# Will this change to a Trainium2 kernel pass its check?

The kernel runs 3 model parts in a row (swinl, fnetl, tinyllama) on the 8 cores of one Trainium2 chip. It is written with Tile and Bass and kept as a source tree under src/, which a build step joins into one file. The check builds it, runs it in the instruction-level simulator with the race detector on, and compares the outputs with a reference. The source before the change passes.

## The change

~~~diff
--- a/src/schedule.py
+++ b/src/schedule.py
@@ -132,7 +132,6 @@
     for i in range(3):
         for n in range(2):
             mlp.down(k, "d", i, n, (1, 6, 7)[(2 * i + n) % 3], (k.act, k.dve)[n])
-    mlp.send_parts(k, "d", k.at["xT2"])
     gate_up.fold(k, 1)
     fnetl_mlp.up(k, "xT2", (4, 5, 0, 1))
     tokens.add(k, "yf", 0, 2, 2)
@@ -145,7 +144,7 @@
     for a in range(2):
         tokens.low_part(k, a)
     tokens.begin_second(k, 2, 3, 6)
-    mlp.send_parts(k, "e", k.at["red2_2"])
+    mlp.send_parts(k, k.at["red2_2"])
     tokens.add(k, "red2_", 2, 3, 6)
     tokens.second_statistics(k, 2, 3, 6, tokens.nothing, lambda: mlp.critical_rows(k, 0, 0), lambda: mlp.critical_rows(k, 1, 1))
     tokens.second(k, 2, 3, 6)
@@ -176,17 +175,16 @@
     gate_up.matmuls(k, (6, 7), (1,))
     gate_up.silu(k, 1)
     gate_up.transpose(k, 0, 1)
+    tokens.begin_second(k, 0, 2, 2)
+    tokens.add(k, "red2_", 0, 2, 2)
     down.residual(k, (0, 1, 2))
-    down.first_half(k, (0, 1, 2))
+    tokens.second_statistics(k, 0, 2, 2, tokens.nothing, lambda: down.first_half(k, (0, 1)), lambda: down.first_half(k, (2,)))
     gate_up.transpose(k, 1, 4)
     down.residual(k, (3,))
     down.first_half(k, (3,))
     down.second_half(k)
-    tokens.begin_second(k, 0, 2, 2)
-    tokens.add(k, "red2_", 0, 2, 2)
-    tokens.second_statistics(k, 0, 2, 2)
     tokens.second(k, 0, 2, 2)
+    tokens.send_rows(k, (2, 3))
     k.rank = k.nc.sync.partition_id()
     down.sums(k)
-    tokens.send_rows(k, (6, 7))
 
--- a/src/swinl/mlp.py
+++ b/src/swinl/mlp.py
@@ -51,13 +51,12 @@
         if j % 2:
             dst, src = (t[name][:, j - 1 : j + 1, :].rearrange("p k r -> p (k r)") for name in ("redc", "partc"))
             k.exchange.send(f"redc{j // 2}", dst, src, done[-2:], rearrange="R (S b) f -> S (R b) f")
-def send_parts(k, batch, *after):
-    lo, hi = BATCHES[batch]
-    k.exchange.send("red5" + batch, k.t["red5"][:, lo:hi], k.t["part5"][:, lo:hi], *(k.at[f"part5_{g}"] for g in range(lo, hi)), *after, rearrange="R (S b) g c -> S (R b) g c")
+def send_parts(k, *after):
+    k.exchange.send("red5", k.t["red5"][:], k.t["part5"][:], *(k.at[f"part5_{g}"] for g in range(5)), *after, rearrange="R (S b) g c -> S (R b) g c")
 def finish(k, b0, *after):
     nc, t = k.nc, k.t
     k.take(b0, b0 + 1)
-    k.pe.wait(k.at["red5d"], k.at["red5e"], k.at["consts"])
+    k.pe.wait(k.at["red5"], k.at["consts"])
     for n in range(2):
         c, out = slice(384 * n, 384 * n + 384), k.arena.bank(b0 + n)[:80, :384]
         for g in range(5):
--- a/src/swinl/plan.py
+++ b/src/swinl/plan.py
@@ -43,10 +43,10 @@
     ("partc", "w_l3", 51968, [128, 6, 384], BF16),
     ("redc", "w_l3", 56576, [128, 6, 384], BF16),
     ("h2deg", "w_in", 0, [128, 8, 480], BF16),
+    ("red5", "w_in", 0, [128, 5, 768], BF16),
     ("hidd", "w_in", 7680, [128, 3, 3, 128], BF16),
     ("part5", "w_in", 9984, [128, 5, 768], BF16),
     ("hide", "x2", 21856, [128, 3, 2, 128], BF16),
-    ("red5", "out", 0, [128, 5, 768], BF16),
     ("x1c", "w_o", 0, [128, 768], BF16),
 ]
 
--- a/src/tinyllama/gate_up.py
+++ b/src/tinyllama/gate_up.py
@@ -2,24 +2,25 @@
 from src.tinyllama.config import CHUNKS
 BANKS = ((0, 1), (4, 5))
 def fold(k, *tiles):
-    nc, t = k.nc, k.t
+    nc, w, g = k.nc, k.t["w_gu"], k.t["g_col"]
     for kt in tiles:
-        for name in ("w_gate", "w_up3"):
-            w, g = t[name], t["g_col"]
-            k.act.wait(k.at[f"{name}{kt}"], k.at["g_col"])
-            k.dve.wait(k.act.mark(nc.scalar.activation(w[:, 8 + kt, :], w[:, 8 + kt, :], ACT.Identity, scale=g[:, 8 + kt : 9 + kt])), k.at[f"{name}{kt}"], k.at["g_col"])
-            k.at[f"{name}_sum{kt}"] = k.dve.mark(nc.vector.scalar_tensor_tensor(out=w[:, kt, :], in0=w[:, kt, :], scalar=g[:, kt : kt + 1], in1=w[:, 8 + kt, :], op0=OP.mult, op1=OP.add))
+        lo, hi, ready = w[:, :, kt, :], w[:, :, 8 + kt, :], (k.at[f"w_gate{kt}"], k.at[f"w_up{kt}"], k.at["g_col"])
+        k.act.wait(*ready)
+        scaled = k.act.mark(nc.scalar.activation(hi, hi, ACT.Identity, scale=g[:, 8 + kt : 9 + kt]))
+        k.dve.wait(*ready)
+        k.dve.wait(k.dve.mark(nc.vector.tensor_scalar_mul(lo, lo, g[:, kt : kt + 1])), scaled)
+        k.at[f"w_gu{kt}"] = k.dve.mark(nc.vector.tensor_tensor(out=lo, in0=lo, in1=hi, op=OP.add))
 def matmuls(k, tiles, chunks=(0, 1)):
     nc, t = k.nc, k.t
     for c in chunks:
         if tiles[0] == 0:
             k.take(*BANKS[c])
     for kt in tiles:
-        k.pe.wait(k.at[f"zT{kt}"], k.at[f"w_gate_sum{kt}"], k.at[f"w_up3_sum{kt}"])
+        k.pe.wait(k.at[f"zT{kt}"], k.at[f"w_gu{kt}"])
         for c in chunks:
             lo, hi = CHUNKS[c]
-            for b, w in zip(BANKS[c], ("w_gate", "w_up3")):
-                inst = nc.tensor.matmul(k.arena.bank(b)[:, : hi - lo], lhsT=t["zT"][:, kt, :], rhs=t[w][:, kt, lo:hi], start=kt == 0, stop=kt == 7)
+            for i, b in enumerate(BANKS[c]):
+                inst = nc.tensor.matmul(k.arena.bank(b)[:, : hi - lo], lhsT=t["zT"][:, kt, :], rhs=t["w_gu"][:, i, kt, lo:hi], start=kt == 0, stop=kt == 7)
             if kt == 7:
                 k.at[f"gu{c}"] = k.pe.mark(inst)
 def silu(k, c):
--- a/src/tinyllama/loads.py
+++ b/src/tinyllama/loads.py
@@ -5,11 +5,11 @@
         out.append((f"w_dn3_{i}", t["w_dn3"][:, lo:hi, :], tiled(src[128 * lo : 128 * hi, :])))
     return out + [("w_dn3_3", t["w_dn3"][:64, 5, :], src[640:, :])]
 def stream_gate_up(k):
-    t, ins, out = k.t, k.ins, []
+    w, out = k.t["w_gu"][:].rearrange("p i (s k) n -> p i s k n", s=2), []
     for kt in range(8):
-        for name, src in (("w_gate", "tinyllama_w_gate"), ("w_up3", "tinyllama_w_up")):
-            both = ins[src].rearrange("(s k p) n -> p s k n", s=2, p=128)
-            out.append((f"{name}{kt}", t[name][:].rearrange("p (s k) n -> p s k n", s=2)[:, :, kt, :], both[:, :, kt, :]))
+        for i, name in enumerate(("gate", "up")):
+            src = k.ins["tinyllama_w_" + name].rearrange("(s k p) n -> p s k n", s=2, p=128)
+            out.append((f"w_{name}{kt}", w[:, i, :, kt, :], src[:, :, kt, :]))
     return out
 def small(k):
     k.at["g_rows"] = k.sp_side.load([(k.t["g_rows"][:], k.ins["tinyllama_g_m"].rearrange("(k c) -> k c", c=128))])
--- a/src/tinyllama/plan.py
+++ b/src/tinyllama/plan.py
@@ -1,7 +1,6 @@
 from src.common.types import BF16, F32
 PLAN = [
-    ("w_gate", "w_l3", 0, [128, 16, 704], BF16),
-    ("w_up3", "w_l3", 22528, [128, 16, 704], BF16),
+    ("w_gu", "w_l3", 0, [128, 2, 16, 704], BF16),
     ("w_dn3", "w_l3", 45056, [128, 6, 2048], BF16),
     ("g_rows", "const", 7168, [16, 128], BF16),
     ("g_col", "const", 7424, [128, 16], F32),
~~~

## Review

The diff moves red5 from region "out" to w_in at offset 0, where h2deg is placed, and merges two sends of red5 into one. It also joins the tiles of the gate and up weights into one, w_gu. The question from the schedule hunks: in which order do the users of h2deg, part5 and red5, the folds and the second-statistics calls stand?

~~~text
$ cat -n src/schedule.py | sed -n '112,191p'
112	        fourier.add(k, i)
113	    warm(k, 2, 0, hot(k))
114	    fourier.send_rows(k)
115	    fourier.positions(k, 2, 1, 7, k.act)
116	    warm(k, 2, 0, hot(k))
117	    fourier.channels(k, 2, 0, both)
118	    fourier.send(k, 2)
119	    fourier.positions(k, 0, 2, 2, k.dve)
120	    tokens.begin_first(k, 2, 3, 6)
121	    for a in range(2):
122	        fourier.channels(k, a, (4, 0)[a], both)
123	        fourier.send(k, a)
124	    tokens.add(k, "yf", 2, 3, 6)
125	    tokens.first(k, 2, 3, 6, tokens.nothing, tokens.nothing, lambda: tokens.begin_first(k, 0, 2, 2))
126	    k.stream.pieces(3, k.at["yf2"])
127	    tokens.send_transposed(k, "xT2", "x1hi", "xT2", 2, 3, 7, k.dve)
128	    tokens.low_part(k, 2)
129	    k.stream.pieces(6, k.at["xT2_sent"])
130	    mlp.up(k, "e", (4, 5, 0))
131	    gate_up.fold(k, 0)
132	    for i in range(3):
133	        for n in range(2):
134	            mlp.down(k, "d", i, n, (1, 6, 7)[(2 * i + n) % 3], (k.act, k.dve)[n])
135	    mlp.send_parts(k, "d", k.at["xT2"])
136	    gate_up.fold(k, 1)
137	    fnetl_mlp.up(k, "xT2", (4, 5, 0, 1))
138	    tokens.add(k, "yf", 0, 2, 2)
139	    fnetl_mlp.down(k, 2, 2, 4, both)
140	    fnetl_mlp.send(k, 2)
141	    tokens.first(k, 0, 2, 2, tokens.nothing, tokens.nothing, lambda: [mlp.down(k, "e", 0, n, n, k.act) for n in range(2)])
142	    mlp.down(k, "e", 1, 0, 0, k.act)
143	    tokens.send_transposed(k, "xT01", "x1hi", "xT01", 0, 2, 7, k.dve)
144	    mlp.down(k, "e", 1, 1, 1, k.act)
145	    for a in range(2):
146	        tokens.low_part(k, a)
147	    tokens.begin_second(k, 2, 3, 6)
148	    mlp.send_parts(k, "e", k.at["red2_2"])
149	    tokens.add(k, "red2_", 2, 3, 6)
150	    tokens.second_statistics(k, 2, 3, 6, tokens.nothing, lambda: mlp.critical_rows(k, 0, 0), lambda: mlp.critical_rows(k, 1, 1))
151	    tokens.second(k, 2, 3, 6)
152	    warm(k, 2, 7, hot(k))
153	    tokens.send_transposed(k, "z", "y1o", "xT2", 2, 3, 7, k.dve)
154	    k.stream.until("w_dn3_3", k.at["z_sent"])
155	    inputs.squares(k)
156	    inputs.scale(k, 6)
157	    gate_up.fold(k, 2)
158	    fnetl_mlp.up(k, "xT01", (2, 3))
159	def tinyllama(k):
160	    inputs.sort(k)
161	    for a in range(2):
162	        gate_up.fold(k, 3 + a)
163	        gate_up.matmuls(k, (a,))
164	        for n in range(2):
165	            fnetl_mlp.down_half(k, a, 0, n, 6 + n)
166	        fnetl_mlp.send(k, a, k.at["z"])
167	    mlp.finish(k, 2, k.at["y0c0"], k.at["y0c1"])
168	    mlp.send_rows(k)
169	    gate_up.fold(k, 5)
170	    gate_up.matmuls(k, (2, 3))
171	    inputs.rows(k, 7)
172	    gate_up.fold(k, 6, 7)
173	    gate_up.matmuls(k, (4, 5))
174	    gate_up.matmuls(k, (6, 7), (0,))
175	    gate_up.silu(k, 0)
176	    gate_up.matmuls(k, (6, 7), (1,))
177	    gate_up.silu(k, 1)
178	    gate_up.transpose(k, 0, 1)
179	    down.residual(k, (0, 1, 2))
180	    down.first_half(k, (0, 1, 2))
181	    gate_up.transpose(k, 1, 4)
182	    down.residual(k, (3,))
183	    down.first_half(k, (3,))
184	    down.second_half(k)
185	    tokens.begin_second(k, 0, 2, 2)
186	    tokens.add(k, "red2_", 0, 2, 2)
187	    tokens.second_statistics(k, 0, 2, 2)
188	    tokens.second(k, 0, 2, 2)
189	    k.rank = k.nc.sync.partition_id()
190	    down.sums(k)
191	    tokens.send_rows(k, (6, 7))
~~~

Lines 130 to 148 put mlp.up "e" and the mlp.down steps "d" and "e" before the send, and the send of "e" follows red2_2. Next, from the diff's mlp.py hunk: which engines write and read h2deg, hidd, part5 and red5, and which marks do they set?

~~~text
$ cat -n src/swinl/mlp.py | sed -n '1,80p'
1	from src.common.gather import to_rank0
2	from src.common.lanes import copy
3	from src.common.types import ACT, OP
4	from src.swinl.config import BATCHES, HIDDEN_TILES
5	from src.swinl.ln_in import col
6	from src.swinl.ln_mid import normalized
7	def up(k, batch, banks):
8	    nc, t = k.nc, k.t
9	    lo, hi = BATCHES[batch]
10	    h, w = normalized(k, batch, True), t["w_up1"][:].rearrange("p k (c m) -> p k m c", m=HIDDEN_TILES)
11	    k.pe.wait(k.at["w_up1"], k.at["h2cg" if batch == "c" else "h2deg"])
12	    for m in range(HIDDEN_TILES):
13	        k.take(banks[m])
14	        out = k.arena.bank(banks[m])[:, : 128 * (hi - lo)]
15	        for kt in range(6):
16	            inst = nc.tensor.matmul(out, lhsT=w[:, kt, m, :], rhs=h[:, :, kt, :], start=kt == 0, stop=kt == 5)
17	        gelu(k, batch, m, out, k.pe.mark(inst), banks[m])
18	def gelu(k, batch, m, out, ready, bank):
19	    blocks = BATCHES[batch][1] - BATCHES[batch][0]
20	    k.act.wait(ready)
21	    dst = k.t["hid" + batch][:, m].rearrange("p a (r b) -> p r a b", b=16)
22	    src = out.rearrange("p (r a b) -> p r a b", a=blocks, b=16)
23	    k.at[f"hid{batch}{m}"] = k.act.mark(k.nc.scalar.activation(dst, src, ACT.Gelu_apprx_tanh, bias=col(k, "b_up", m)))
24	    k.give([k.at[f"hid{batch}{m}"]], bank)
25	def down(k, batch, i, n, bank, lane, *after):
26	    nc, t = k.nc, k.t
27	    g, c = BATCHES[batch][0] + i, slice(384 * n, 384 * n + 384)
28	    k.pe.wait(k.at["w_dn1"], *(k.at[f"hid{batch}{m}"] for m in range(HIDDEN_TILES)))
29	    k.take(bank)
30	    out = k.arena.bank(bank)[:, :384]
31	    for m in range(HIDDEN_TILES):
32	        inst = nc.tensor.matmul(out, lhsT=t["hid" + batch][:, m, i, :], rhs=t["w_dn1"][:, m, c], start=m == 0, stop=m == 2)
33	    lane.wait(k.pe.mark(inst), *after)
34	    done = copy(k, lane, t["part5"][:, g, c], out)
35	    k.give([done], bank)
36	    k.at.setdefault(f"part5_{g}", []).append(done)
37	def down_channels(k, banks):
38	    nc, t = k.nc, k.t
39	    k.pe.wait(k.at["w_dn1"], *(k.at[f"hidc{m}"] for m in range(HIDDEN_TILES)))
40	    done = []
41	    for j in range(6):
42	        b = banks[j % len(banks)]
43	        k.take(b)
44	        out = k.arena.bank(b)[:, :384]
45	        for m in range(HIDDEN_TILES):
46	            inst = nc.tensor.matmul(out, lhsT=t["w_dn1"][:, m, 128 * j : 128 * j + 128], rhs=t["hidc"][:, m].rearrange("p a r -> p (a r)"), start=m == 0, stop=m == 2)
47	        lane = (k.dve, k.act)[j % 2]
48	        lane.wait(k.pe.mark(inst))
49	        done.append(copy(k, lane, t["partc"][:, j, :], out))
50	        k.give(done[-1:], b)
51	        if j % 2:
52	            dst, src = (t[name][:, j - 1 : j + 1, :].rearrange("p k r -> p (k r)") for name in ("redc", "partc"))
53	            k.exchange.send(f"redc{j // 2}", dst, src, done[-2:], rearrange="R (S b) f -> S (R b) f")
54	def send_parts(k, batch, *after):
55	    lo, hi = BATCHES[batch]
56	    k.exchange.send("red5" + batch, k.t["red5"][:, lo:hi], k.t["part5"][:, lo:hi], *(k.at[f"part5_{g}"] for g in range(lo, hi)), *after, rearrange="R (S b) g c -> S (R b) g c")
57	def finish(k, b0, *after):
58	    nc, t = k.nc, k.t
59	    k.take(b0, b0 + 1)
60	    k.pe.wait(k.at["red5d"], k.at["red5e"], k.at["consts"])
61	    for n in range(2):
62	        c, out = slice(384 * n, 384 * n + 384), k.arena.bank(b0 + n)[:80, :384]
63	        for g in range(5):
64	            at = 128 - 16 * g
65	            inst = nc.tensor.matmul(out, lhsT=t["wsel"][:, at : at + 80], rhs=t["red5"][:, g, c], start=g == 0, stop=g == 4)
66	        k.dve.wait(k.pe.mark(inst), k.at["x1b"], *after)
67	        k.at[f"y0_{n}"] = k.dve.mark(nc.vector.tensor_tensor(out=t["y0"][:80, c], in0=out, in1=t["x1"][:80, c], op=OP.add))
68	        k.give([k.at[f"y0_{n}"]], b0 + n)
69	def critical_rows(k, n, bank):
70	    nc, t = k.nc, k.t
71	    k.take(bank)
72	    k.pe.wait(k.at["xrow"], k.at["consts"])
73	    out = k.arena.bank(bank)[:, :384]
74	    for a in range(3):
75	        at = 128 - 16 * (5 + a)
76	        x = t["xrow"][:, a].rearrange("b r (j c) -> b j r c", c=16)[:, 3 * n : 3 * n + 3]
77	        inst = nc.tensor.matmul(out, lhsT=t["wsel"][:16, at : at + 128], rhs=x, start=a == 0, stop=a == 2)
78	    k.act.wait(k.pe.mark(inst))
79	    k.at[f"y0c{n}"] = copy(k, k.act, t["y0"][64:128, 384 * n : 384 * n + 384], out[64:128, :])
80	    k.give([k.at[f"y0c{n}"]], bank)
~~~

The mlp.py lines show pe reading h2deg only through normalized(); part5 is copied by act or dve; finish reads red5 on pe at line 65. Both batches of hidden are read by down. Next, from the diff's plan hunk: which tiles are placed in regions w_in, out and w_l3, at which offsets, and does any other tile share bytes with red5 or w_gu?

~~~text
$ grep -rnE '"(w_in|out|w_l3)"|w_gate|w_up3|w_gu' src
src/swinl/plan.py:4:    ("w_q", "w_in", 0, [128, 6, 384], BF16),
src/swinl/plan.py:5:    ("w_k", "w_in", 4608, [128, 6, 384], BF16),
src/swinl/plan.py:6:    ("w_v", "w_in", 9216, [128, 6, 384], BF16),
src/swinl/plan.py:7:    ("vtab", "w_in", 13824, [128, 3, 480], BF16),
src/swinl/plan.py:22:    ("xw", "w_in", 16704, [128, 2, 768], BF16),
src/swinl/plan.py:23:    ("p", "w_in", 19776, [128, 2, 4, 256], BF16),
src/swinl/plan.py:24:    ("xn", "w_l3", 0, [128, 2, 768], BF16),
src/swinl/plan.py:25:    ("hT", "w_l3", 3072, [128, 6, 256], BF16),
src/swinl/plan.py:26:    ("qT", "w_l3", 6144, [128, 3, 256], BF16),
src/swinl/plan.py:27:    ("kT", "w_l3", 7680, [128, 3, 256], BF16),
src/swinl/plan.py:28:    ("v", "w_l3", 9216, [128, 2, 12, 33], BF16),
src/swinl/plan.py:29:    ("pT", "w_l3", 25088, [128, 4, 8, 128], BF16),
src/swinl/plan.py:30:    ("mix", "w_l3", 14912, [128, 3, 2, 128], BF16),
src/swinl/plan.py:31:    ("mix_got", "w_l3", 17984, [128, 3, 2, 128], BF16),
src/swinl/plan.py:32:    ("mixT", "w_l3", 19520, [128, 2, 3, 4, 32], BF16),
src/swinl/plan.py:33:    ("x_own", "w_l3", 33280, [128, 768], BF16),
src/swinl/plan.py:34:    ("x_got", "w_l3", 21056, [128, 768], BF16),
src/swinl/plan.py:35:    ("b_v", "w_l3", 24128, [1, 384], BF16),
src/swinl/plan.py:41:    ("h2cg", "w_l3", 45056, [128, 8, 6, 48], BF16),
src/swinl/plan.py:42:    ("hidc", "w_l3", 49664, [128, 3, 3, 128], BF16),
src/swinl/plan.py:43:    ("partc", "w_l3", 51968, [128, 6, 384], BF16),
src/swinl/plan.py:44:    ("redc", "w_l3", 56576, [128, 6, 384], BF16),
src/swinl/plan.py:45:    ("h2deg", "w_in", 0, [128, 8, 480], BF16),
src/swinl/plan.py:46:    ("hidd", "w_in", 7680, [128, 3, 3, 128], BF16),
src/swinl/plan.py:47:    ("part5", "w_in", 9984, [128, 5, 768], BF16),
src/swinl/plan.py:49:    ("red5", "out", 0, [128, 5, 768], BF16),
src/common/arena.py:4:    "w_in": 24576,
src/common/arena.py:9:    "w_l3": 69632,
src/common/arena.py:10:    "out": 13312,
src/tinyllama/plan.py:3:    ("w_gate", "w_l3", 0, [128, 16, 704], BF16),
src/tinyllama/plan.py:4:    ("w_up3", "w_l3", 22528, [128, 16, 704], BF16),
src/tinyllama/plan.py:5:    ("w_dn3", "w_l3", 45056, [128, 6, 2048], BF16),
src/tinyllama/plan.py:15:    ("hidT3", "w_in", 4608, [128, 6, 128], BF16),
src/tinyllama/plan.py:17:    ("y2", "w_in", 21248, [48, 512], BF16),
src/tinyllama/plan.py:20:    ("y2g", "out", 9216, [128, 4, 512], BF16),
src/tinyllama/loads.py:10:        for name, src in (("w_gate", "tinyllama_w_gate"), ("w_up3", "tinyllama_w_up")):
src/tinyllama/gate_up.py:7:        for name in ("w_gate", "w_up3"):
src/tinyllama/gate_up.py:18:        k.pe.wait(k.at[f"zT{kt}"], k.at[f"w_gate_sum{kt}"], k.at[f"w_up3_sum{kt}"])
src/tinyllama/gate_up.py:21:            for b, w in zip(BANKS[c], ("w_gate", "w_up3")):
src/fnetl/plan.py:23:    ("x1f", "w_in", 19200, [128, 3, 128], F32),
(44 lines in all)
~~~

That grep showed hidT3 of src/tinyllama/plan.py line 15 at w_in 4608, inside red5's new bytes 0 to 7680 (5 times 768 times 2), and y2 at w_in 21248; four of 44 lines stayed unshown, so the list is incomplete. What are the full tiles and regions of this plan, with their places, around hidT3?

~~~text
$ cat -n src/tinyllama/plan.py | sed -n '1,30p'
1	from src.common.types import BF16, F32
2	PLAN = [
3	    ("w_gate", "w_l3", 0, [128, 16, 704], BF16),
4	    ("w_up3", "w_l3", 22528, [128, 16, 704], BF16),
5	    ("w_dn3", "w_l3", 45056, [128, 6, 2048], BF16),
6	    ("g_rows", "const", 7168, [16, 128], BF16),
7	    ("g_col", "const", 7424, [128, 16], F32),
8	    ("ms", "const", 7488, [128, 8], F32),
9	    ("rms_own", "w_dft", 32320, [128, 2], F32),
10	    ("rms", "w_dft", 32352, [128, 2], F32),
11	    ("square", "w_dft", 32384, [128, 128], BF16),
12	    ("zT", "w_dft", 17408, [128, 8, 128], BF16),
13	    ("th", "w_dft", 4096, [128, 704], F32),
14	    ("hid3", "w_dft", 6912, [128, 704], BF16),
15	    ("hidT3", "w_in", 4608, [128, 6, 128], BF16),
16	    ("part3", "x2", 23392, [128, 2048], BF16),
17	    ("y2", "w_in", 21248, [48, 512], BF16),
18	    ("gated", "w_dft", 8704, [128, 704], F32),
19	    ("red3", "x2", 17760, [96, 2048], BF16),
20	    ("y2g", "out", 9216, [128, 4, 512], BF16),
21	]
~~~

The tinyllama plan gave hidT3 at w_in 4608 to 6144 (6 times 128 times 2) and y2 as its two tiles in w_in. The earlier region list stopped in src/fnetl/plan.py at line 23 with x1f in w_in at 19200. Which further FNet tiles lie in w_in, in w_l3 or in w_dft, and which ones touch bytes 0 to 7680 of w_in?

~~~text
$ cat -n src/fnetl/plan.py | sed -n '1,45p'
1	from src.common.types import BF16, F32
2	PLAN = [
3	    ("cs", "w_dft", 0, [128, 2, 1024], BF16),
4	    ("tT", "w_dft", 4096, [128, 3, 2, 384], BF16),
5	    ("t_rows", "w_dft", 8704, [128, 2, 3, 384], BF16),
6	    ("rows2", "x2", 14848, [8, 5, 128], BF16),
7	    ("w_up2", "w_mlp2", 0, [128, 8, 512], BF16),
8	    ("w_dn2", "w_mlp2", 8192, [128, 4, 1024], BF16),
9	    ("gains", "x2", 13824, [128, 4, 128], BF16),
10	    ("b_up2b", "const", 5280, [128, 4], BF16),
11	    ("b_up2", "const", 5312, [128, 4], F32),
12	    ("x1o", "w_dft", 30528, [128, 3, 96], BF16),
13	    ("xs", "w_dft", 29184, [128, 3, 128], BF16),
14	    ("pq", "w_dft", 27648, [128, 2, 384], BF16),
15	    ("xrow", "x2", 7680, [16, 3, 8, 128], BF16),
16	    ("part2", "w_o", 0, [128, 3, 1024], BF16),
17	    ("red2", "w_dft", 13312, [128, 3, 1024], BF16),
18	    ("x1hi", "w_o", 6144, [128, 3, 128], BF16),
19	    ("x1lo", "w_o", 6912, [128, 3, 128], BF16),
20	    ("y1o", "w_o", 7680, [128, 3, 128], BF16),
21	    ("st3", "w_dft", 32128, [128, 3, 6], F32),
22	    ("mv3", "w_dft", 32224, [128, 3, 8], F32),
23	    ("x1f", "w_in", 19200, [128, 3, 128], F32),
24	    ("y1row", "w_in", 22272, [48, 1024], BF16),
25	    ("hid2", "w_dft", 8704, [128, 4, 3, 128], BF16),
26	    ("t1", "w_dft", 11776, [128, 3, 128], F32),
27	    ("xTo", "w_dft", 31104, [128, 3, 128], BF16),
28	    ("xT01", "w_dft", 19456, [128, 8, 2, 128], BF16),
29	    ("xT2", "w_dft", 23552, [128, 8, 128], BF16),
30	    ("y1g", "out", 3072, [128, 2, 1024], BF16),
31	    ("z_rows", "out", 7168, [128, 1024], BF16),
32	]
~~~

The FNet plan lists x1f and y1row in w_in, both from byte 19200 up, so its tiles miss bytes 0 to 7680. The remaining later overlap seen is hidT3. From the diff's gate_up hunk and the transpose calls in the schedule: when is hidT3 written relative to red5's pe reads, and does in-place fold of w_gu keep its waits and banks?

~~~text
$ cat -n src/tinyllama/gate_up.py | sed -n '1,60p'
1	from src.common.types import ACT, BF16, OP
2	from src.tinyllama.config import CHUNKS
3	BANKS = ((0, 1), (4, 5))
4	def fold(k, *tiles):
5	    nc, t = k.nc, k.t
6	    for kt in tiles:
7	        for name in ("w_gate", "w_up3"):
8	            w, g = t[name], t["g_col"]
9	            k.act.wait(k.at[f"{name}{kt}"], k.at["g_col"])
10	            k.dve.wait(k.act.mark(nc.scalar.activation(w[:, 8 + kt, :], w[:, 8 + kt, :], ACT.Identity, scale=g[:, 8 + kt : 9 + kt])), k.at[f"{name}{kt}"], k.at["g_col"])
11	            k.at[f"{name}_sum{kt}"] = k.dve.mark(nc.vector.scalar_tensor_tensor(out=w[:, kt, :], in0=w[:, kt, :], scalar=g[:, kt : kt + 1], in1=w[:, 8 + kt, :], op0=OP.mult, op1=OP.add))
12	def matmuls(k, tiles, chunks=(0, 1)):
13	    nc, t = k.nc, k.t
14	    for c in chunks:
15	        if tiles[0] == 0:
16	            k.take(*BANKS[c])
17	    for kt in tiles:
18	        k.pe.wait(k.at[f"zT{kt}"], k.at[f"w_gate_sum{kt}"], k.at[f"w_up3_sum{kt}"])
19	        for c in chunks:
20	            lo, hi = CHUNKS[c]
21	            for b, w in zip(BANKS[c], ("w_gate", "w_up3")):
22	                inst = nc.tensor.matmul(k.arena.bank(b)[:, : hi - lo], lhsT=t["zT"][:, kt, :], rhs=t[w][:, kt, lo:hi], start=kt == 0, stop=kt == 7)
23	            if kt == 7:
24	                k.at[f"gu{c}"] = k.pe.mark(inst)
25	def silu(k, c):
26	    nc, t = k.nc, k.t
27	    lo, hi = CHUNKS[c]
28	    g, u = (k.arena.bank(b)[:, : hi - lo] for b in BANKS[c])
29	    th, gated = t["th"][:, lo:hi], t["gated"][:, lo:hi]
30	    k.act.wait(k.at[f"gu{c}"], k.at["rms"])
31	    k.dve.wait(k.act.mark(nc.scalar.activation(th, g, ACT.Tanh, scale=t["rms"][:, 0:1])), k.at["rms"])
32	    k.dve.then(nc.vector.scalar_tensor_tensor(out=gated, in0=th, scalar=1.0, in1=g, op0=OP.add, op1=OP.mult))
33	    k.at[f"hid3_{c}"] = k.dve.mark(nc.vector.scalar_tensor_tensor(out=t["hid3"][:, lo:hi], in0=u, scalar=t["rms"][:, 1:2], in1=gated, op0=OP.mult, op1=OP.mult))
34	    k.give([k.at[f"hid3_{c}"]], *BANKS[c])
35	def transpose(k, c, b):
36	    nc, t = k.nc, k.t
37	    lo, hi = CHUNKS[c]
38	    k.take(b)
39	    k.pe.wait(k.at[f"hid3_{c}"])
40	    pt = k.arena.bank(b, dtype=BF16)[:, :384].rearrange("p (k c) -> p k c", c=128)
41	    for j in range(3):
42	        at = lo + 128 * j
43	        w = min(128, hi - at)
44	        inst = nc.tensor.transpose(pt[:w, j, :], t["hid3"][:, at : at + w], t["ident"][:])
45	    k.act.wait(k.pe.mark(inst))
46	    if c == 0:
47	        done = k.act.mark(nc.scalar.copy(t["hidT3"][:, :3, :], pt))
48	    else:
49	        nc.scalar.copy(t["hidT3"][:, 3:5, :], pt[:, :2, :])
50	        done = k.act.mark(nc.scalar.copy(t["hidT3"][:64, 5, :], pt[:64, 2, :]))
51	    k.at[f"hidT3_{c}"] = done
52	    k.give([done], b)
~~~

The gate_up lines show hidT3 copied by act after transposes on pe, the engine that reads red5 at finish. The new fold waits on k.at names w_up plus kt, and mlp.up waits on k.at w_up1 at line 11, a name the new stream also uses. Where are w_up1, w_up2, the stream and its pieces set, awaited and stopped?

~~~text
$ grep -rnE 'w_up|stream|class .*Stream|def (pieces|until|add)\b|h2deg|hidT3|second_statistics' src
src/swinl/mlp.py:10:    h, w = normalized(k, batch, True), t["w_up1"][:].rearrange("p k (c m) -> p k m c", m=HIDDEN_TILES)
src/swinl/mlp.py:11:    k.pe.wait(k.at["w_up1"], k.at["h2cg" if batch == "c" else "h2deg"])
src/swinl/plan.py:9:    ("w_up1", "w_mlp1", 0, [128, 6, 384], BF16),
src/swinl/plan.py:45:    ("h2deg", "w_in", 0, [128, 8, 480], BF16),
src/swinl/loads.py:7:def stream(k):
src/swinl/loads.py:12:def stream_out(k):
src/swinl/loads.py:14:def stream_mlp(k):
src/swinl/loads.py:16:    return [("w_up1", t["w_up1"][:], runs(ins["swinl_w_up"])), ("w_dn1", t["w_dn1"][:], runs(ins["swinl_w_down"]))]
src/swinl/oproj.py:7:def add(k, m):
src/schedule.py:32:def hot(k, name="w_up1"):
src/schedule.py:37:        swinl_loads.stream(k),
src/schedule.py:38:        swinl_loads.stream_out(k),
src/schedule.py:39:        swinl_loads.stream_mlp(k),
src/schedule.py:40:        fnetl_loads.stream_tables(k),
src/schedule.py:41:        fnetl_loads.stream(k),
src/schedule.py:42:        tiny_loads.stream_gate_up(k),
src/schedule.py:43:        tiny_loads.stream_down(k),
src/schedule.py:45:        k.stream.add(loads)
src/schedule.py:48:    k.stream.until("w_v")
src/schedule.py:50:    k.stream.until("w_dn1")
src/schedule.py:54:    k.stream.until("sin_t")
src/schedule.py:77:    k.stream.pieces(3, k.at["mix_got2_sent"], k.at["x_got_sent"])
src/schedule.py:100:    k.stream.pieces(2, k.at["h2cg"], k.at["x1_1"], *(k.at[f"mix_got{m}_sent"] for m in range(3)))
src/schedule.py:101:    k.pe.wait(k.at["w_up1"])
src/schedule.py:110:    k.stream.pieces(2, k.at["redc2_sent"])
src/schedule.py:126:    k.stream.pieces(3, k.at["yf2"])
src/schedule.py:129:    k.stream.pieces(6, k.at["xT2_sent"])
src/schedule.py:150:    tokens.second_statistics(k, 2, 3, 6, tokens.nothing, lambda: mlp.critical_rows(k, 0, 0), lambda: mlp.critical_rows(k, 1, 1))
src/schedule.py:154:    k.stream.until("w_dn3_3", k.at["z_sent"])
src/schedule.py:187:    tokens.second_statistics(k, 0, 2, 2)
src/common/stream.py:4:class Stream:
src/common/stream.py:8:    def add(self, loads):
src/common/stream.py:18:    def until(self, last, *after):
src/common/stream.py:22:    def pieces(self, n, *after):
src/common/kernel.py:4:from src.common.stream import Side, Stream
src/common/kernel.py:14:        self.stream, self.exchange = Stream(self), Exchange(self)
src/tinyllama/down.py:15:        inst = nc.tensor.matmul(k.arena.bank(BANKS[n]), lhsT=t["hidT3"][:w, m, :], rhs=t["w_dn3"][:w, m, 512 * n : 512 * n + 512], start=False, stop=m == HID_TILES - 1)
src/tinyllama/down.py:18:    k.pe.wait(k.at["hidT3_0"], k.at["w_dn3_0"], k.at["w_dn3_1"])
src/tinyllama/down.py:23:    k.pe.wait(k.at["hidT3_1"], *(k.at[f"w_dn3_{i}"] for i in range(4)))
src/tinyllama/plan.py:4:    ("w_up3", "w_l3", 22528, [128, 16, 704], BF16),
(63 lines in all)
~~~

The grep put w_up1 in swinl/loads.py line 16 and in hot() at schedule.py line 32, with awaits at mlp.py line 11 and schedule.py line 101; 23 of 63 lines were unshown, so the uses of w_up2 remain open. How does src/common/stream.py key k.at, and does a second load of the same name overwrite the mark or its semaphore?

~~~text
$ cat -n src/common/stream.py | sed -n '1,50p'
1	RING = 4
2	HEAD = 10
3	PIECE = 4096
4	class Stream:
5	    def __init__(self, k):
6	        self.k, self.n, self.queue, self.begun = k, 0, [], []
7	        self.ring = [k.tc.alloc_semaphore(f"load_{i}") for i in range(RING + HEAD)]
8	    def add(self, loads):
9	        for name, dst, src in loads:
10	            rows = dst.shape[1] if len(dst.shape) == 3 else 1
11	            step = rows
12	            while step > 1 and 2 * step * dst.shape[-1] > PIECE:
13	                step = -(-step // 2)
14	            for lo in range(0, rows, step):
15	                hi = min(lo + step, rows)
16	                part = (dst, src) if rows == 1 else (dst[:, lo:hi, :], src[:, lo:hi, :])
17	                self.queue.append((name if hi == rows else None, *part))
18	    def until(self, last, *after):
19	        self.k.sp.wait(*after)
20	        while self.issue() != last:
21	            pass
22	    def pieces(self, n, *after):
23	        self.k.sp.wait(*after)
24	        for _ in range(n):
25	            self.issue()
26	    def issue(self):
27	        k = self.k
28	        name, dst, src = self.queue.pop(0)
29	        i, turn = (RING + self.n, 0) if self.n < HEAD else ((self.n - HEAD) % RING, (self.n - HEAD) // RING)
30	        self.n += 1
31	        if turn:
32	            k.sp.wait((self.ring[i], 16 * turn))
33	        k.nc.sync.dma_start(out=dst, in_=src).then_inc(self.ring[i], 16)
34	        self.begun.append((self.ring[i], 16 * (turn + 1)))
35	        if name:
36	            k.at[name], self.begun = self.begun, []
37	        return name
38	class Side:
39	    def __init__(self, k, lane, name):
40	        self.k, self.lane, self.name, self.n = k, lane, name, 0
41	    def load(self, parts, *after):
42	        sem = self.k.tc.alloc_semaphore(f"{self.name}_{self.n}")
43	        self.n += 1
44	        self.lane.wait(*after)
45	        for dst, src in parts:
46	            self.lane.e.dma_start(out=dst, in_=src).then_inc(sem, 16)
47	        return sem, 16 * len(parts)
~~~

Stream.issue keys k.at by plain name, so the later w_up1 and w_up2 loads replace the earlier marks. From the fifteenth issue on, sp first waits for the load four issues back on the ring; the semaphores of the first ten issues are not reused. Next, from the moved tinyllama lines: which banks do down.residual, first_half, second_half and sums take and give?

~~~text
$ cat -n src/tinyllama/down.py | sed -n '1,60p'
1	from src.common.lanes import copy
2	from src.tinyllama.config import HID_TILES
3	BANKS = (6, 7, 0, 1)
4	SUMS = (4, 5)
5	def residual(k, chunks):
6	    t = k.t
7	    k.take(*(BANKS[n] for n in chunks))
8	    k.pe.wait(k.at["z_rows"], k.at["eighth"])
9	    for n in chunks:
10	        k.nc.tensor.matmul(k.arena.bank(BANKS[n]), lhsT=t["eighth"][:], rhs=t["z_rows"][:, 512 * (n % 2) : 512 * (n % 2) + 512], start=True, stop=False)
11	def part(k, n, tiles):
12	    nc, t = k.nc, k.t
13	    for m in tiles:
14	        w = 64 if m == HID_TILES - 1 else 128
15	        inst = nc.tensor.matmul(k.arena.bank(BANKS[n]), lhsT=t["hidT3"][:w, m, :], rhs=t["w_dn3"][:w, m, 512 * n : 512 * n + 512], start=False, stop=m == HID_TILES - 1)
16	    return inst
17	def first_half(k, chunks):
18	    k.pe.wait(k.at["hidT3_0"], k.at["w_dn3_0"], k.at["w_dn3_1"])
19	    for n in chunks:
20	        part(k, n, range(3))
21	def second_half(k):
22	    t = k.t
23	    k.pe.wait(k.at["hidT3_1"], *(k.at[f"w_dn3_{i}"] for i in range(4)))
24	    for n in range(4):
25	        m = k.pe.mark(part(k, n, range(3, HID_TILES)))
26	        lane, c = (k.dve, k.act)[n % 2], slice(512 * n, 512 * n + 512)
27	        lane.wait(m)
28	        bank = k.arena.bank(BANKS[n])
29	        done = copy(k, lane, t["part3"][:, c], bank)
30	        k.give([done], BANKS[n])
31	        k.exchange.send(f"red3_{n}", t["red3"][:, c], t["part3"][32:, c], done, rearrange="R (S b) f -> S (R b) f")
32	def sums(k):
33	    nc, t = k.nc, k.t
34	    k.take(*SUMS)
35	    halves, done = [k.arena.bank(b)[:48, :256] for b in SUMS], []
36	    for n in range(4):
37	        k.pe.wait(k.at[f"red3_{n}"])
38	        for i, y in enumerate(halves):
39	            at = 512 * n + 256 * i
40	            inst = nc.tensor.matmul(y, lhsT=t["wsel12"][:, 36 - 12 * n : 84 - 12 * n], rhs=t["red3"][:, at : at + 256], start=n == 0, stop=n == 3)
41	            if n == 3:
42	                done.append(k.pe.mark(inst))
43	    for i, lane in enumerate((k.dve, k.act)):
44	        lane.wait(done[i])
45	        done[i] = copy(k, lane, t["y2"][:, 256 * i : 256 * i + 256], halves[i])
46	        k.give([done[i]], SUMS[i])
47	    k.exchange.send("y2g", t["y2g"][32:], t["y2"][:], done, repeat="R (n b) f -> S (R b) n f", sizes={"n": 4})
~~~

The down lines show BANKS 6, 7, 0, 1 taken in residual and given in second_half, and SUMS 4 and 5. The diff moves tokens.begin_second and add ahead of down.residual, second_statistics to between residual and the second transpose, and send_rows ahead of k.rank; tokens.second stays after down.second_half. How does src/fnetl/tokens.py place their banks, tiles and waits?

~~~text
$ cat -n src/fnetl/tokens.py | sed -n '1,80p'
1	from src.common import norm
2	from src.common.lanes import copy
3	from src.common.types import BF16, OP
4	def window(k, h):
5	    return k.t["wsel"][:, 128 - 16 * h : 256 - 16 * h]
6	def columns(k, lo, hi, bank):
7	    n, ap = hi - lo, k.arena.bank(bank)
8	    return ap[:, : 128 * n], ap[:, 128 * n : 130 * n], ap[:, 130 * n : 131 * n]
9	def eps(k, lo, hi, bank):
10	    k.nc.tensor.matmul(columns(k, lo, hi, bank)[1], lhsT=k.t["ones_f"][:], rhs=k.t["eps_row"][:, : 2 * (hi - lo)], start=False, stop=False, skip_group_check=True)
11	def begin_first(k, lo, hi, bank):
12	    nc, t = k.nc, k.t
13	    k.take(bank)
14	    k.pe.wait(k.at["xrow"], k.at["consts"], k.at["mean8"], k.at["eps_row"])
15	    x = t["xrow"][:, lo:hi].rearrange("b a r (j c) -> b j a r c", c=16)
16	    for h in range(8):
17	        nc.tensor.matmul(columns(k, lo, hi, bank)[0], lhsT=window(k, h)[:16], rhs=x[:, h], start=h == 0, stop=False, skip_group_check=True)
18	    eps(k, lo, hi, bank)
19	def begin_second(k, lo, hi, bank):
20	    nc, t = k.nc, k.t
21	    k.take(bank)
22	    k.pe.wait(k.at["rows2"], *(k.at[f"{name}{a}"] for name in ("x1hi", "x1lo") for a in range(lo, hi)))
23	    v = columns(k, lo, hi, bank)[0]
24	    nc.tensor.matmul(v, lhsT=t["blk8"][:], rhs=t["rows2"][:, 4, :].unsqueeze(1).to_broadcast([8, hi - lo, 128]), start=True, stop=False, skip_group_check=True)
25	    for name in ("x1hi", "x1lo"):
26	        nc.tensor.matmul(v, lhsT=t["ident"][:], rhs=t[name][:, lo:hi, :], start=False, stop=False, skip_group_check=True)
27	    eps(k, lo, hi, bank)
28	def add(k, name, lo, hi, bank):
29	    nc, t = k.nc, k.t
30	    k.pe.wait(*(k.at[f"{name}{a}"] for a in range(lo, hi)))
31	    for h in range(8):
32	        inst = nc.tensor.matmul(columns(k, lo, hi, bank)[0], lhsT=window(k, h), rhs=t["red2"][:, lo:hi, 128 * h : 128 * h + 128], start=False, stop=h == 7, skip_group_check=True)
33	    k.at[f"v_{name}{lo}"] = k.pe.mark(inst)
34	def nothing():
35	    pass
36	def statistics(k, name, lo, hi, bank, meanwhile):
37	    nc, t, n = k.nc, k.t, hi - lo
38	    tiles, token, deviation = columns(k, lo, hi, bank)
39	    mv = t["mv3"][:, lo:hi, :]
40	    k.dve.wait(k.at[f"v_{name}{lo}"], k.at["gains"])
41	    for i in range(n):
42	        m = k.dve.mark(nc.vector.bn_stats(out=t["st3"][:, lo + i, :], in_=tiles[:, 128 * i : 128 * i + 128]))
43	    k.dve.wait(m)
44	    for i in range(n):
45	        m = k.dve.mark(nc.vector.bn_aggr(out=mv[:, i, 0:2], in_=t["st3"][:, lo + i, :]))
46	    meanwhile[0]()
47	    k.pe.wait(m)
48	    m = k.pe.mark(nc.tensor.matmul(deviation, lhsT=t["dev8"][:], rhs=mv[:, :, 0], start=False, stop=True, skip_group_check=True))
49	    k.dve.wait(m)
50	    for i in range(n):
51	        d = deviation[:, i : i + 1]
52	        m = k.dve.mark(nc.vector.scalar_tensor_tensor(out=mv[:, i, 1:2], in0=d, scalar=d, in1=mv[:, i, 1:2], op0=OP.mult, op1=OP.add))
53	    meanwhile[1]()
54	    k.pe.wait(m)
55	    m = k.pe.mark(nc.tensor.matmul(token, lhsT=t["mean8"][:], rhs=mv[:, :, 0:2], start=False, stop=True, skip_group_check=True))
56	    meanwhile[2]()
57	    k.dve.wait(m)
58	    m = k.at[f"mean_{name}{lo}"] = k.dve.mark(nc.vector.tensor_copy(mv[:, :, 2:4], token.rearrange("p (a c) -> p a c", c=2)))
59	    k.at[f"rstd_{name}{lo}"] = norm.rsqrt(k, mv[:, :, 5], mv[:, :, 3], m)
60	def normalize(k, name, lo, hi, bank, i, out):
61	    nc, t = k.nc, k.t
62	    tiles = columns(k, lo, hi, bank)[0].rearrange("p (a c) -> p a c", c=128)
63	    k.dve.wait(k.at[f"mean_{name}{lo}"])
64	    for a in range(lo, hi):
65	        m = k.dve.mark(nc.vector.scalar_tensor_tensor(out=t["t1"][:, a, :], in0=tiles[:, a - lo], scalar=t["mv3"][:, a, 2:3], in1=t["gains"][:, i, :], op0=OP.subtract, op1=OP.mult))
66	    k.give([m], bank)
67	    k.dve.wait(m, k.at[f"rstd_{name}{lo}"])
68	    for a in range(lo, hi):
69	        k.at[f"{out}{a}"] = k.dve.mark(nc.vector.scalar_tensor_tensor(out=t[out][:, a, :], in0=t["t1"][:, a, :], scalar=t["mv3"][:, a, 5:6], in1=t["gains"][:, i + 1, :], op0=OP.mult, op1=OP.add))
70	def first(k, lo, hi, bank, *meanwhile):
71	    statistics(k, "yf", lo, hi, bank, meanwhile or (nothing,) * 3)
72	    normalize(k, "yf", lo, hi, bank, 0, "x1hi")
73	def second_statistics(k, lo, hi, bank, *meanwhile):
74	    statistics(k, "red2_", lo, hi, bank, meanwhile or (nothing,) * 3)
75	def second(k, lo, hi, bank):
76	    normalize(k, "red2_", lo, hi, bank, 2, "y1o")
77	def low_part(k, a):
78	    nc, t = k.nc, k.t
79	    m = k.dve.mark(nc.vector.scalar_tensor_tensor(out=t["x1f"][:, a, :], in0=t["t1"][:, a, :], scalar=t["mv3"][:, a, 5:6], in1=t["gains"][:, 1, :], op0=OP.mult, op1=OP.add))
80	    k.dve.wait(m, k.at[f"x1hi{a}"])
~~~

The statistics lines show bank 2 taken by begin_second and given by normalize; the new meanwhile callbacks, down.first_half, issue on pe. For chunks 0 to 2 residual and first_half use 6, 7 and 0, and for chunk 3 bank 1, so their banks are apart from bank 2. Whether send_rows uses k.rank was not in those lines. What do lines 80 on of the tokens file show of send_rows: banks, waits, y1row, y1g and any rank?

~~~text
$ cat -n src/fnetl/tokens.py | sed -n '80,130p'
80	    k.dve.wait(m, k.at[f"x1hi{a}"])
81	    k.at[f"x1lo{a}"] = k.dve.mark(nc.vector.tensor_tensor(out=t["x1lo"][:, a, :], in0=t["x1f"][:, a, :], in1=t["x1hi"][:, a, :], op=OP.subtract))
82	def send_transposed(k, name, src, dst, lo, hi, bank, lane):
83	    nc, t = k.nc, k.t
84	    k.take(bank)
85	    pt = k.arena.bank(bank, dtype=BF16)[:, : 128 * (hi - lo)]
86	    for a in range(lo, hi):
87	        k.pe.wait(k.at[f"{src}{a}"])
88	        inst = nc.tensor.transpose(pt[:, 128 * (a - lo) : 128 * (a - lo) + 128], t[src][:, a, :], t["ident"][:])
89	    lane.wait(k.pe.mark(inst))
90	    own = t["xTo"][:, lo:hi, :].rearrange("p a c -> p (a c)")
91	    done = copy(k, lane, own, pt)
92	    k.give([done], bank)
93	    to = t[dst][:]
94	    k.exchange.send(name, to.rearrange("p r a c -> p r (a c)") if hi - lo > 1 else to, own, done, repeat="R p f -> S p R f")
95	def send_rows(k, banks):
96	    nc, t = k.nc, k.t
97	    k.take(*banks)
98	    done = []
99	    for i, (bank, lane) in enumerate(zip(banks, (k.dve, k.act))):
100	        out = k.arena.bank(bank)
101	        for a in range(2):
102	            k.pe.wait(k.at[f"y1o{a}"])
103	            for j in range(4):
104	                h = 4 * i + j
105	                inst = nc.tensor.matmul(out[32 * a : 32 * a + 16, 128 * j : 128 * j + 128], lhsT=t["ident"][:, 16 * h : 16 * h + 16], rhs=t["y1o"][:, a, :], start=True, stop=True, skip_group_check=True)
106	        lane.wait(k.pe.mark(inst))
107	        for a in range(2):
108	            m = copy(k, lane, t["y1row"][32 * a : 32 * a + 16, 512 * i : 512 * i + 512], out[32 * a : 32 * a + 16, :])
109	        done.append(m)
110	        k.give([m], bank)
111	    for a in range(2):
112	        k.exchange.send(f"y1g{a}", t["y1g"][:, a, :], t["y1row"][32 * a : 32 * a + 16, :], *done, repeat="R b c -> S (R b) c")
~~~

send_rows takes its given banks 2 and 3, waits for y1o, sends from y1row and uses no rank. Still open: whether red2_2 on the sender proves each receiver's h2deg reads done, and which mark fnetl_mlp.up awaits for w_up2. From red5's send call: how does the Exchange class in src/common build the wait and the semaphore of one send?

~~~text
$ grep -rnE . src/common/exchange.py
1:class Exchange:
2:    def __init__(self, k):
3:        self.k, self.n = k, 0
4:    def send(self, name, dst, src, *after, **form):
5:        k, tc = self.k, self.k.tc
6:        got, sent = tc.alloc_semaphore(f"got_{self.n}", fresh=True), tc.alloc_semaphore(f"sent_{self.n}")
7:        self.n += 1
8:        k.pool.wait(*after)
9:        i = k.nc.gpsimd.remote_dma_broadcast_einops(dst, src, remote_sem=got, local_sem=sent, **form)
10:        k.at[name] = got, i.ins.remote_sem_inc()
11:        k.at[name + "_sent"] = sent, k.nc.gpsimd.remote_dma_broadcast_local_sem_inc
12:        k.sent.append(k.at[name + "_sent"])
~~~

Exchange.send showed a fresh got semaphore per send, with pool waiting for its marks; it did not list receivers, and which mark fnetl_mlp.up awaits for w_up2 was not shown. One of the 44 lines also stays unseen. The question now is whether the moved red5, the reused names and the earlier token rows are ordered.

## Verdict

1. red5 moves to w_in 0 to 7680 (5 x 768 x 2), over h2deg (8 x 480 x 2) and hidT3 at 4608; hidd starts at 7680.
2. h2deg: mlp.up "e" reads it on pe (schedule.py 130), before fnetl_mlp.down and send (139, 140). The single send still waits for red2_2, so a peer's part 2 likely proves that peer is past line 130. Exchange.send keeps one fresh semaphore, with pool waiting first.
3. hidT3: finish (167) reads red5 on pe; act copies hidT3 (gate_up.py 45-50) after later transposes on pe (178), so the overwrite follows the reads.
4. Names w_up1 and w_up2 now collide with older loads in k.at. schedule.py 101 likely still waits for the old w_up1. From the fifteenth issue on, Stream.issue waits on the ring entry four back, so a later mark orders ring pieces at least four issues older, except those of the first ten issues. The uses of w_up2 were not read, so this stays open but likely harmless.
5. w_gu keeps the bytes of both weights (16 x 704 x 2 = 22528); fold waits for both loads and for its product, with one more bf16 rounding.
6. Banks: begin_second holds 2, residual 6, 7, 0 then 1, transpose 1 and 4, send_rows 2 and 3, sums 4 and 5; no cycle was found.
7. y1g is sent earlier, but red5 has left out. One of the 44 lines is unseen. The weightiest risk, h2deg, comes out ordered: passes.

Forecast: passes.

## The check

~~~text
tile_stack_swinl_fnetl_tinyllama.py: 37 modules, 1587 lines
Relative error of output 0 in the simulator: 4.289e-03
Relative error of output 1 in the simulator: 5.456e-03
Relative error of output 2 in the simulator: 6.962e-03
1 passed
~~~

## What the pass rests on

The check passed with three relative errors below 7e-03, so the changed order holds, though the pass does not say why. Red5 now lies over h2deg, and red2_2 is the one mark in the send's waits that stands for an arrival from the peers. Does the kernel fail, and with which message, when that wait alone is taken out of the send at schedule.py?

The wait for red2_2 guards h2deg on the receiving core: red5 now occupies the same bytes at w_in 0 to 7680. A peer's part 2 arrives only after its pe has gone through mlp.up "e", the last reader of h2deg. Without the wait, the send's marks are the sender's own part5 copies; xT2, which its pe awaits before the last of them, is sent by the peers before mlp.up "e". A remote write into red5 is then unordered with the receiver's pe read of h2deg, so a data race should be reported.

~~~diff
--- a/src/schedule.py
+++ b/src/schedule.py
@@ -144,7 +144,7 @@
     for a in range(2):
         tokens.low_part(k, a)
     tokens.begin_second(k, 2, 3, 6)
-    mlp.send_parts(k, k.at["red2_2"])
+    mlp.send_parts(k)
     tokens.add(k, "red2_", 2, 3, 6)
     tokens.second_statistics(k, 2, 3, 6, tokens.nothing, lambda: mlp.critical_rows(k, 0, 0), lambda: mlp.critical_rows(k, 1, 1))
     tokens.second(k, 2, 3, 6)
~~~

The race detector should stop the run with RaceCondition, between a remote DMA write into red5 and a pe matmul reading h2deg in w_in on another core; the build itself should go through.

~~~text
tile_stack_swinl_fnetl_tinyllama.py: 37 modules, 1587 lines
E   concourse.bass_interp.WorkerRaceCondition: Worker process crashed during simulation: 1 (exit code 1), 2 (exit code 1), 3 (exit code 1), 4 (exit code 1), 6 (exit code 1)
E   Worker 1 raised bass_rust.RaceCondition: Multi-core race on timed_kernel/red5_151: prior op issued by core 0, current op issued by core 6 (detected on core 0)
E   WRITE(timed_kernel/red5_151) without proper synchronization with prior op READ(timed_kernel/h2deg_150) which is core 0 PE instruction #541, but this WRITE is only synchronized with core 0 PE instructions through #528.
E   Prior Instruction I-1299 :  PE Matmult out=[dt.float32@arena_psum_set:[[4096, 128], [1, 256]]] in=[dt.bfloat16@timed_kernel/h2deg_150_set+288:[[3840, 128], [480, 8], [1, 32]], dt.bfloat16@timed_kernel/w_up1_114_set+2:[[2304, 128], [3, 128]]] start_tensor_calc=True stop_tensor_calc=False tile_size=(128, 128) tile_position=(0, 0)  layer=timed_kernel
E   Current Instruction I-1502 :  PL RemoteDMABroadcastHostgenTriggerAnt wait:S[act_lane]>=73 out=[dt.bfloat16@timed_kernel/red5_151_set:[[3840, 128], [1, 3840]]] in=[dt.bfloat16@timed_kernel/part5_153_set:[[3840, 128], [1, 3840]]] contiguous_bytes=7680 remote_sem=163 remote_sem_name=got_17 local_sem_update=SyncUpdate(sync_type='semaphore', id=164, ant_name='sent_17', update_mode='sem-add-imm', update_value=16, update_reg=None) src_stride_d=4194304 src_stride_i=262144 src_stride_j=0 dst_stride_s=4194304 dst_stride_i=262144 dst_stride_j=0 dim_i=16 dim_j=1 dst_shared=False cce=0 cce_dtype=0 replica_group_size=8 port_peer_only=False  layer=timed_kernel
E   Prior READ AP: PhysicalAccessPattern(ap=[[3840, 128], [480, 8], [1, 32]], offset=288, dtype=dt.bfloat16, dynamic_ap_info=None, memref='timed_kernel/h2deg_150', memsetref='timed_kernel/h2deg_150_set', shape_register=None, bass_ap=None)
E   Current WRITE AP: PhysicalAccessPattern(ap=[[3840, 16], [1, 3840]], offset=368640, dtype=dt.bfloat16, dynamic_ap_info=None, memref='timed_kernel/red5_151', memsetref='timed_kernel/red5_151_set', shape_register=None, bass_ap=None)
E   Shadow view of prior READ:1116
E   Shadow view of current WRITE:1169
E   Prior Instruction Traceback:
E     File "test_sim_stack_swinl_fnetl_tinyllama.py", line 1161, in test_tile_stack_swinl_fnetl_tinyllama
E       _rtest()
E     File "test_sim_stack_swinl_fnetl_tinyllama.py", line 867, in test_tile_stack_swinl_fnetl_tinyllama
E       _ret = tile_stack_swinl_fnetl_tinyllama_kernel(tc, ins, outs)
E     File "src/main.py:6, in tile_stack_swinl_fnetl_tinyllama_kernel
E       schedule__run(tc, ins, outs)
E     File "src/schedule.py:28, in schedule__run
E       schedule__fnetl(k)
E     File "src/schedule.py:130, in schedule__fnetl
E       swinl_mlp__up(k, "e", (4, 5, 0))
E     File "src/swinl/mlp.py:16, in swinl_mlp__up
E       inst = nc.tensor.matmul(out, lhsT=w[:, kt, m, :], rhs=h[:, :, kt, :], start=kt == 0, stop=kt == 5)
E   Current Instruction Traceback:
E     File "test_sim_stack_swinl_fnetl_tinyllama.py", line 1161, in test_tile_stack_swinl_fnetl_tinyllama
E       _rtest()
E     File "test_sim_stack_swinl_fnetl_tinyllama.py", line 867, in test_tile_stack_swinl_fnetl_tinyllama
E       _ret = tile_stack_swinl_fnetl_tinyllama_kernel(tc, ins, outs)
E     File "src/main.py:6, in tile_stack_swinl_fnetl_tinyllama_kernel
E       schedule__run(tc, ins, outs)
E     File "src/schedule.py:28, in schedule__run
E       schedule__fnetl(k)
E     File "src/schedule.py:147, in schedule__fnetl
E       swinl_mlp__send_parts(k)
E     File "src/swinl/mlp.py:55, in swinl_mlp__send_parts
E       k.exchange.send("red5", k.t["red5"][:], k.t["part5"][:], *(k.at[f"part5_{g}"] for g in range(5)), *after, rearrange="R (S b) g c -> S (R b) g c")
E     File "src/common/exchange.py:9, in send
E       i = k.nc.gpsimd.remote_dma_broadcast_einops(dst, src, remote_sem=got, local_sem=sent, **form)
E     File "concourse/bass.py", line 830, in remote_dma_broadcast_einops
E   (The other workers' errors are in this exception's `raised`, and on stderr.)
1 failed
~~~

## Why

In src/swinl/plan.py the change places red5 at w_in 0, on the bytes of h2deg, which mlp.up "e" reads on PE (src/schedule.py line 130). The merged send waits for red2_2, the peers' part 2; fnetl_mlp.send of part 2 (line 140 before the change) stands after that read in the schedule. The changed kernel passed; with this mark alone removed, RaceCondition named core 6's write to red5 against core 0's PE read of h2deg, instruction 541, where the write was synchronized only through 528. The runs do not isolate hidT3's overlap, the reused w_up names, the earlier token statistics or the earlier send_rows. In these runs, a send into red5 over h2deg's bytes held when it waited for red2_2, and raced with a peer's read when its marks were the sender's part5 copies alone.

Read before the verdict: src/schedule.py:112-191, src/swinl/mlp.py:1-80, src/tinyllama/plan.py:1-30, src/fnetl/plan.py:1-45, src/tinyllama/gate_up.py:1-60, src/common/stream.py:1-50, src/tinyllama/down.py:1-60, src/fnetl/tokens.py:1-80, src/fnetl/tokens.py:80-130.
